# Will this change to a Trainium2 kernel pass its check?

The kernel runs 3 model parts in a row (t5enc, olmod, granited) on the 8 cores of one Trainium2 chip. It is written with Tile and Bass and kept as a source tree under src/, which a build step joins into one file. The check builds it, runs it in the instruction-level simulator with the race detector on, and compares the outputs with a reference. The source before the change passes.

## The change

~~~diff
--- a/src/olmod/consts.py
+++ b/src/olmod/consts.py
@@ -18,10 +18,11 @@
     rotation(L.nc, L.rot, L.const.ident_f[:], L.cols[:, 0:1], L.cols[:, 1:2], 64)
 def no_keys(L):
     L.nc.gpsimd.memset(L.kt_new[:], 0.0)
+def no_values(L):
+    L.nc.gpsimd.memset(L.v_new, 0.0)
 def masks(L):
     pool = L.nc.gpsimd
-    for t in (L.qm[:], L.v_new):
-        pool.memset(t, 0.0)
+    pool.memset(L.qm[:], 0.0)
     pool.memset(L.mask_a[:], NEG)
     pool.affine_select(
         out=L.mask_a[:], in_=L.mask_a[:], compare_op=ALU.not_equal, fill=0.0, base=0,
--- a/src/olmod/loads.py
+++ b/src/olmod/loads.py
@@ -3,7 +3,7 @@
 from src.common.rope import angle_moves
 from src.common.stream import Load
 from src.olmod.config import D, DC, DOWN_HOLDS, EARLY, FL, GATE_UP_HOLDS, GU, HD, HL, LANES, NG, NJ, NL, PIECE, SHORT
-from src.olmod.plan import results
+from src.olmod.plan import silu_tile
 def rows(L):
     ins, b, g = L.ins, L.row_b, L.row_g
     moves = angle_moves(b, ins, 64, 2)
@@ -15,22 +15,22 @@
     L.wqkv = [L.arena.tile(n, [128, DC * NL], BF16, at) for n, at in zip(("wq", "wk", "wv"), L.at_w)]
     srcs = (L.ins[n][:, :].rearrange("(p c) n -> p (c n)", p=128) for n in ("w_q", "w_k", "w_v"))
     L.stream.run("olmod_qkv", [Load(t, src, piece=SHORT, lanes=EARLY) for t, src in zip(L.wqkv, srcs)])
-    L.kc, L.vc = list(L.first_keys), []
-    flat = groups(L, "k_past")
-    L.stream.plain(*[Load(None, flat[:, n, :], t, piece=SHORT) for n, t in enumerate(L.kc)])
+    L.kc, L.vc = (list(spare) for spare in L.spare)
+    for name, tiles in (("k_past", L.kc), ("v_past", L.vc)):
+        flat = groups(L, name)
+        L.stream.plain(*[Load(None, flat[:, n, :], t, piece=SHORT) for n, t in enumerate(tiles)])
 def groups(L, name):
     return L.ins[name].rearrange("b h s e -> (b h s e)").rearrange("(g p f) -> p g f", g=NG, p=128)
-def cached(L, tiles, name, places, **how):
-    flat, loads = groups(L, name), []
-    for n, at in enumerate(places, len(tiles)):
+def cached(L, tiles, name, places, upto):
+    flat, loads, how = groups(L, name), [], dict(piece=SHORT, lanes=EARLY)
+    for n, at in zip(range(len(tiles), upto), places[len(tiles) - NG :]):
         tiles.append(t := L.arena.tile(f"{name}{n}", [128, NJ * HD], BF16, at))
         loads.append(Load(t, flat[:, n, :], **how))
     L.stream.run(f"olmod_{name}{len(tiles)}", loads)
 def keys(L, upto):
-    cached(L, L.kc, "k_past", L.at_keys[len(L.kc) : upto], piece=SHORT, lanes=EARLY)
+    cached(L, L.kc, "k_past", L.at_keys, upto)
 def values(L, upto):
-    how = dict(lanes=LANES) if upto == NG else dict(piece=SHORT, lanes=EARLY)
-    cached(L, L.vc, "v_past", L.at_values[len(L.vc) : upto], **how)
+    cached(L, L.vc, "v_past", L.at_values, upto)
 def output(L):
     L.wo = L.arena.tile("wo", [128, DC, NL], BF16, L.at_w[0])
     L.stream.run("olmod_wo", [Load(L.wo, by_partition(L.ins["w_o"]), piece=PIECE)])
@@ -65,6 +65,6 @@
     last = [part(f"d13{q}", [2, 512], 1, columns[:, :, q, :], None) for q in range(2)]
     L.wd[1][3] = [[last[q][:, n, :] for q in range(2)] for n in range(2)]
     L.stream.run("olmod_down", loads)
-    assert at == L.at_keys[-1], "behind values 0-7"
-    results(L)
+    assert at == L.at_values[-1], "behind values 3-10"
+    silu_tile(L)
 
--- a/src/olmod/plan.py
+++ b/src/olmod/plan.py
@@ -9,7 +9,6 @@
 W = 8 * KIB
 GROUP = 4 * KIB
 KT = NJ * 128 * 2
-FIRST = 3
 def allocate(L):
     a = L.arena
     L.v_dram = L.nc.dram_tensor("v_new_rows", [B, NL], BF16)
@@ -18,17 +17,14 @@
     early_rows(L, first)
     keys, tail = b.slots(GROUP, 6), c.slots(GROUP, 5)
     assert c.next == d.next, "zone d follows c"
-    key9, values, last = d.take(GROUP), d.slots(GROUP, 7), d.slots(GROUP, 2)
-    L.at_keys = [*[None] * FIRST, *keys, key9, *last]
-    L.at_values = [*values, *e.slots(GROUP, 4)]
+    d.take(GROUP)
+    L.at_keys, L.at_values = keys, d.slots(GROUP, 9)
     L.at_gate_up = [*L.at_w[1:], *keys[::2], tail[0], tail[2], tail[4]]
     over, spare = a.zone("c"), a.zone("g")
     L.kt_ring = Ring(a.tile, [*over.slots(KT, 4), *spare.slots(KT, 2)])
     L.kt_new, L.r_qk = over("kt_new", [NG, GP, SG]), over("r_qk", [2, B], F32)
+    results(L, e)
     landings(L, e)
-    e.take(2 * GROUP)
-    L.at_values.append(e.take(GROUP))
-    e.take(NG * HD * 2)
     masks(L, a.zone("h", 512))
     softmax(L, a.zone("g"))
     late_tiles(L, a.zone("g"), spare, a.zone("h", 512))
@@ -77,9 +73,9 @@
     at = z.next
     L.mt_all = z("mt_all", [DC, B])
     L.x1t = L.arena.tile("x1t", [128, DC, B], BF16, at)
-def results(L):
-    tile, at = L.arena.tile, L.at_values
-    L.x1n = tile("x1n", [B, N_CORES, NL], F32, at[7])
-    L.res = tile("res", [B, D], BF16, at[9])
-    L.sg = tile("sg", [B, 2, FL // 2], F32, L.at_keys[-1])
+def results(L, z):
+    L.x1n, L.res = z("x1n", [N_CORES, NL], F32, parts=B), z("res", [D], parts=B)
+    z.take(GROUP)
+def silu_tile(L):
+    L.sg = L.arena.tile("sg", [B, 2, FL // 2], F32, L.at_values[-1])
 
--- a/src/olmod/steps.py
+++ b/src/olmod/steps.py
@@ -66,6 +66,7 @@
         "new_values": lambda: qkv.project_v(L),
         "place_values": lambda: qkv.place_v(L),
         "no_keys": lambda: consts.no_keys(L),
+        "no_values": lambda: consts.no_values(L),
         "keys": lambda *groups: keys(L, *groups),
         "open_scores": lambda: attn.open_scores(L),
         "place_qk": lambda: qkv.finish_qk(L),
--- a/src/schedule.py
+++ b/src/schedule.py
@@ -24,21 +24,20 @@
     F01 X2 F02 F03 X3 O4 O5 X4 F04 X5
 """
 FEED_FORWARD = """
-    olmod.allocate olmod.load_qkv G1 D0 olmod.rows J0 G2 Z0 D1 olmod.load_keys:4 J1 G3 Z1 D2 olmod.x
-    W0 olmod.load_keys:6 J2 G4 W1 Z2 D3 olmod.load_keys:8 olmod.turn_x J3 olmod.rotation G5 W2 Z3
-    olmod.load_keys:12 olmod.load_values:7 olmod.queries J4 J5 olmod.squares olmod.gain olmod.masks
-    olmod.tables D4 olmod.new_values D5 olmod.no_keys olmod.place_values olmod.load_output
-    olmod.load_gate_up:2 W3
+    olmod.allocate olmod.load_qkv G1 D0 olmod.rows J0 G2 Z0 D1 olmod.load_keys:8 J1 G3 Z1 D2 I0
+    olmod.x W0 olmod.load_keys:9 J2 G4 Z2 D3 I1 W1 olmod.load_keys:10 olmod.turn_x J3 olmod.rotation
+    G5 Z3 olmod.load_keys:12 olmod.load_values:7 olmod.queries J4 J5 olmod.squares olmod.gain
+    olmod.masks olmod.tables D4 I2 W2 olmod.new_values D5 I3 olmod.no_keys W3 olmod.no_values
+    olmod.place_values olmod.load_values:12 olmod.load_output olmod.load_gate_up:2
 """
 KEYS = """
     olmod.rotate olmod.keys:0,1 olmod.place_qk olmod.keys:2 olmod.open_scores olmod.keys:3
-    olmod.scores:0 olmod.keys:4 Z:4,0,2 olmod.load_gate_up:3 olmod.keys:5 Z:4,2,4 olmod.keys:6
-    Z:4,4,6 olmod.keys:7 Z:4,6,8 olmod.scores:1 Z:5,0,3 olmod.load_gate_up:4 olmod.keys:8
-    olmod.load_gate_up:5 Z:5,3,5 olmod.keys:9 Z:5,5,8
+    olmod.scores:0 olmod.keys:4 Z:4,0,2 olmod.keys:5 Z:4,2,4 olmod.keys:6
+    Z:4,4,6 olmod.keys:7 olmod.load_gate_up:3 Z:4,6,8 olmod.scores:1 Z:5,0,3 olmod.keys:8
+    Z:5,3,5 olmod.keys:9 olmod.load_gate_up:4 Z:5,5,8 I4 I5
 """
 OLMOD = """
-    load_values:12 keys:10,11 scores:2 load_gate_up:8 t5enc.W4
-    t5enc.W5 values load_down
+    keys:10,11 load_gate_up:5 scores:2 load_gate_up:8 t5enc.W4 t5enc.W5 values load_down
     granited.allocate mix granited.vectors granited.load_early granited.constants output
     granited.own_gains granited.rope residual hidden down settle sum result
 """
@@ -58,7 +57,7 @@
     t5enc.open_layer(t5)
     ol.ss_all = plan.next_landing(t5, 2 * OLMOD_ROWS)
     ol.v_new = plan.done_rows(t5, [NEW_GROUPS, NEW_WIDTH])
-    ol.first_keys = [plan.spare(t5, n) for n in range(plan.SPARE)]
+    ol.spare = plan.spare(t5)
     run("t5enc", START)
     t5enc.late_constants(t5)
     with ex.block(plan.block(t5)):
--- a/src/t5enc/config.py
+++ b/src/t5enc/config.py
@@ -13,6 +13,7 @@
 N_SN, N_PB, N_PT = 2, 4, 8
 N_XY = 3
 N_HID = 3
+N_LAND = 3
 SSQ_GROUPS = ((0,), (1,), (2, 3), (4, 5))
 SPEC = {
     "w_q": (None, EVERY),
--- a/src/t5enc/down.py
+++ b/src/t5enc/down.py
@@ -2,8 +2,9 @@
 from src.common.evacuate import copier
 from src.common.exchange import SLICES
 from src.common.layout import span
+from src.common.order import after
 from src.common.routes import on_rank0
-from src.t5enc.config import D, DC, N_HID, NF
+from src.t5enc.config import D, DC, N_HID, N_LAND, NF, NT
 from src.t5enc.plan import out_view, part_out, part_view
 WIDE = 512
 def down(L, i):
@@ -14,7 +15,13 @@
             L.nc.tensor.matmul(bank[:], hid, w, start=j == 0, stop=j == NF - 1)
     for q, bank in enumerate(banks):
         copier(L.nc, q + 1)(part_out(L, i)[:, span(q, 1, WIDE)], bank[:])
-    L.ex.scatter(("part", i), part_view(L, i), part_out(L, i), SLICES)
+    key = ("part", i)
+    if i >= N_LAND:
+        mark = L.nc.gpsimd.memset(out_view(L, i)[0:1, 0, 0:1], 0.0)
+    L.ex.send(key, part_view(L, i), part_out(L, i), SLICES, how="rearrange")
+    if i >= N_LAND:
+        after(L.tc, L.ex.sent[key][-1], mark.ins.name, "rows i - 3 are done with")
+    L.ex.arrive(key, [part_view(L, i)])
 def residual(L, i):
     bank = L.sums_ring.bank()
     for m in range(DC // P):
@@ -29,7 +36,9 @@
         L.nc.vector.tensor_tensor(out if r == 7 else y, y if r else out, parts[:, r, :], ALU.add)
     if hi < 8:
         return
-    L.ex.gather(("out", i), out_view(L, i), out)
+    L.ex.send(("out", i), out_view(L, i), out)
+def arrive_out(L, i):
+    L.ex.arrive(("out", i), [out_view(L, i)], hold=i + N_LAND < NT)
 def store_out(L, i):
     rows = L.out[i * P : (i + 1) * P, :].rearrange("p (r c) -> p r c", r=8)
     on_rank0(L.tc, ENG.SP, lambda: L.nc.sync.dma_start(out=rows, in_=out_view(L, i)))
--- a/src/t5enc/plan.py
+++ b/src/t5enc/plan.py
@@ -2,18 +2,19 @@
 from src.common.base import F32, KIB, N_CORES, P
 from src.common.exchange import Block
 from src.t5enc.config import (
-    DC, DH, FC, HEADS, KT_D, N_HID, N_PB, N_PT, N_SN, N_XY, NF, NT, SSQ_GROUPS, STRIP, T, D,
+    DC, DH, FC, HEADS, KT_D, N_HID, N_LAND, N_PB, N_PT, N_SN, N_XY, NF, NT, SSQ_GROUPS, STRIP, T, D,
 )
 WK_O, XT_O, WQ_O, WV_O = 0, 8 * KIB, 32 * KIB, 40 * KIB
 MIX_O = 0
 PART_O = 24 * KIB
-SPARE_O, SPARE = 32 * KIB, 3
+SPARE_O = [at * KIB for at in (32, 36, 40, 12, 16, 20)]
 XYRAW_O = 44 * KIB
 LAND = 48 * KIB
 SN_O = 0
 PB_O = SN_O + N_SN * T * 4
 PT_O = PB_O + N_PB * T * 2
 OUT_O = 0
+SPARE_F = [at * KIB for at in (12, 16, 20)]
 JUNK_O = PT_O
 SCRATCH = PT_O + N_PT * T * 2
 def allocate(L):
@@ -77,13 +78,14 @@
 def xy_view(L, i):
     return L.xy[i][:].rearrange("p (r c) -> p r c", r=8)
 def part_view(L, i):
-    return cut(L.land, MIX_O + 4 * KIB * i, [8, DC])
+    return cut(L.land, MIX_O + 4 * KIB * (i % N_LAND), [8, DC])
 def part_out(L, i):
     return cut(L.land, PART_O + i % 2 * 4 * KIB, [D])
-def spare(L, n):
-    return cut(L.land, SPARE_O + 4 * KIB * n, [2 * KIB])
+def spare(L):
+    slots = lambda tile, places: [cut(tile, at, [2 * KIB]) for at in places]
+    return slots(L.land, SPARE_O), slots(L.scratch, SPARE_F)
 def out_view(L, i):
-    return cut(L.scratch, OUT_O + 4 * KIB * i, [8, DC])
+    return cut(L.scratch, OUT_O + 4 * KIB * (i % N_LAND), [8, DC])
 def done_rows(L, shape):
     return cut(L.scratch, OUT_O, shape)
 def out_rows(L, n):
--- a/src/t5enc/steps.py
+++ b/src/t5enc/steps.py
@@ -106,6 +106,7 @@
         "D": lambda i: down.down(L, i),
         "J": lambda i: down.residual(L, i),
         "Z": lambda i, *part: down.total(L, i, *part),
+        "I": lambda i: down.arrive_out(L, i),
         "W": lambda i: down.store_out(L, i),
     }
 def steps(L):
~~~

## Review

The change rotates part and out rows over three landing slots and hands six land and three scratch spare slots to key and value groups. What do send, arrive, hold and scatter do in src/common/exchange.py?

~~~text
$ cat -n src/common/exchange.py | sed -n '1,80p'
1	from contextlib import contextmanager
2	from typing import NamedTuple
3	from concourse import mybir
4	from src.common.base import GROUPS
5	from src.common.order import forget
6	SLOTS = "R p f -> S p R f"
7	ONE_ROW = "R p f -> S (R p) f"
8	SLICES = "R p (S f) -> S p R f"
9	class Block(NamedTuple):
10	    landings: list
11	    exchanges: int
12	class Exchange:
13	    def __init__(self, tc):
14	        self.tc, self.nc, self.cc = tc, tc.nc, None
15	        self.log = []
16	    @contextmanager
17	    def block(self, b):
18	        with self.tc.collective(replica_groups=GROUPS, shared_outs=b.landings, sems=b.exchanges) as self.cc:
19	            self.sem, self.owed, self.sent = {}, {}, {}
20	            yield self
21	            assert len(self.sem) == b.exchanges
22	        self.cc = None
23	    def _sem(self, key):
24	        if key not in self.sem:
25	            self.sem[key] = self.cc.sems[len(self.sem)]
26	        return self.sem[key]
27	    def send(self, key, dst, src, pattern=SLOTS, how="repeat"):
28	        inc = self.cc.remote_dma_broadcast_einops(dst, src, remote_sem=self._sem(key), **{how: pattern})
29	        self.owed[key] = self.owed.get(key, 0) + inc
30	        self.sent.setdefault(key, []).append(self.cc.last_trigger)
31	        self.log.append(self.cc.last_trigger.ins.name)
32	    def arrive(self, key, aps, hold=False):
33	        mark = self.cc.wait_inc(self.sem[key], self.owed[key], acquire=aps, block_collective=hold)
34	        self.log.append(mark.ins.name)
35	        return mark
36	    def gather(self, key, dst, src, pattern=SLOTS):
37	        self.send(key, dst, src, pattern)
38	        self.arrive(key, [dst])
39	        return dst
40	    def scatter(self, key, dst, src, pattern):
41	        self.send(key, dst, src, pattern, how="rearrange")
42	        self.arrive(key, [dst])
43	    def forget_own_send(self, key, inst):
44	        for trigger in self.sent[key]:
45	            forget(
46	                self.tc, inst, trigger, "the arrivals cover this core's own block",
47	                query=mybir.DependencyQuery.ANY_SYNC,
48	            )
49	    def settle(self, *sources):
50	        for t in sources:
51	            self.nc.gpsimd.memset(t[0:1, 0:1], 0.0)
~~~

send calls remote_dma_broadcast_einops and stores the trigger; arrive calls wait_inc with acquire and block_collective=hold. Hazards: remote writes into reused part or out rows before readers finish elsewhere; spare slots shared with live tiles; I and W order. What lies at each byte of land and scratch in src/t5enc/plan.py?

~~~text
$ cat -n src/t5enc/plan.py | sed -n '1,80p'
1	from src.common.arena import cut
2	from src.common.base import F32, KIB, N_CORES, P
3	from src.common.exchange import Block
4	from src.t5enc.config import (
5	    DC, DH, FC, HEADS, KT_D, N_HID, N_PB, N_PT, N_SN, N_XY, NF, NT, SSQ_GROUPS, STRIP, T, D,
6	)
7	WK_O, XT_O, WQ_O, WV_O = 0, 8 * KIB, 32 * KIB, 40 * KIB
8	MIX_O = 0
9	PART_O = 24 * KIB
10	SPARE_O, SPARE = 32 * KIB, 3
11	XYRAW_O = 44 * KIB
12	LAND = 48 * KIB
13	SN_O = 0
14	PB_O = SN_O + N_SN * T * 4
15	PT_O = PB_O + N_PB * T * 2
16	OUT_O = 0
17	JUNK_O = PT_O
18	SCRATCH = PT_O + N_PT * T * 2
19	def allocate(L):
20	    a = L.arena
21	    e, f = a.zone("e"), a.zone("f")
22	    L.land, L.scratch = e("land", [LAND // 2]), f("scratch", [SCRATCH // 2])
23	    L.w_qkv = [cut(L.land, o, [KT_D, DC]) for o in (WQ_O, WK_O, WV_O)]
24	    L.xt, L.xyraw = cut(L.land, XT_O, [KT_D, T]), cut(L.land, XYRAW_O, [2, T])
25	    L.junk = cut(L.scratch, JUNK_O, [D])
26	    x, xy = a.zone("b"), a.zone("b")
27	    L.x = [x(f"x{i}", [D]) for i in range(NT)]
28	    L.xy = [xy(f"xy{i}", [16 * P]) for i in range(NT)]
29	    weights, down = a.zone("d"), a.zone("c")
30	    L.w_g, L.w_u = weights("w_g", [KT_D, FC]), weights("w_u", [KT_D, FC])
31	    L.w_d = down("w_d", [NF, D])
32	    attention(L, a.zone("a"))
33	    strips, ffn = a.zone("g"), a.zone("g")
34	    L.bias = [strips(f"bias{h}", [STRIP]) for h in range(HEADS)]
35	    feed_forward(L, ffn, a.zone("h"))
36	def attention(L, z):
37	    L.w_o = z("w_o", [KT_D, DC])
38	    L.qt, L.kt = z("qt", [2, T]), z("kt", [2, T])
39	    L.rb = z("rb", [T], F32)
40	    L.xs, L.xres = z("xs", [NT, DC]), z("xres", [2, T])
41	    L.mixq = [z(f"mixq{n}", [DC]) for n in range(2)]
42	    L.mixt = [z(f"mixt{n}", [2 * P]) for n in range(2)]
43	    L.xyp = [z(f"xyp{n}", [2 * P]) for n in range(N_XY)]
44	    L.sq = [z(f"sq{n}", [2 * P]) for n in range(N_XY)]
45	    L.ssqcol = [z(f"ssqcol{n}", [32]) for n in range(2)]
46	    L.ssqrow = [z(f"ssqrow{n}", [32 * len(group)]) for n, group in enumerate(SSQ_GROUPS)]
47	    L.v = z("v", [NT, HEADS, DH + 1])
48	    L.flip = z("flip", [P])
49	    L.g_a, L.g_af, L.g_m = z("g_a", [KT_D]), z("g_af", [KT_D], F32), z("g_m", [2])
50	    L.ssx, L.rstd, L.split = z("ssx", [NT], F32), z("rstd", [NT], F32), z("split", [2 * NT])
51	    L.nmax = z("nmax", [2 * 2 * NT], F32)
52	    L.rinv = z("rinv", [NT, HEADS], F32)
53	    z.next = z.hi - 32
54	    L.mhalf = z("mhalf", [1], F32)
55	def feed_forward(L, z, sums):
56	    L.hid = [z(f"hid{n}", [NF * P]) for n in range(N_HID)]
57	    L.gu = [z(f"gu{n}", [2 * P]) for n in range(3)]
58	    L.gl = [z(f"gl{n}", [P]) for n in range(3)]
59	    L.rb2 = [z(f"rb2_{n}", [P], F32) for n in range(2)]
60	    L.sst = [z(f"sst{n}", [8 * 32]) for n in range(2)]
61	    L.outp = [z(f"outp{n}", [DC]) for n in range(3)]
62	    L.sum = z("sum", [DC], F32)
63	    L.ssq2, L.rstd2, L.split2 = z("ssq2", [8 * NT], F32), z("rstd2", [NT], F32), z("split2", [2 * NT])
64	    L.ssq = [sums(f"ssq_in{n}", [8 * 32 * len(group)]) for n, group in enumerate(SSQ_GROUPS)]
65	    L.colf, L.rowf = sums("colf", [32], F32), sums("rowf", [32], F32)
66	def attention_banks(L):
67	    a = L.arena
68	    L.pt_bank, (L.o_bank,), L.s = a.fixed("t5enc exps"), a.fixed("t5enc products"), a.fixed("t5enc scores", 1024)
69	    L.ring = a.banks("t5enc attention")
70	def block(L):
71	    free = [L.land[:, 0 : XT_O // 2], L.scratch[:, SCRATCH // 2 - 16 :]]
72	    return Block([*free, *(t[:] for t in (*L.xy, *L.ssq))], 4 * NT + len(SSQ_GROUPS) + 1)
73	def next_landing(L, n):
74	    return cut(L.ssq[0], 0, [n], F32)[0:N_CORES]
75	def mix_view(L, i):
76	    return cut(L.land, MIX_O + 4 * KIB * i, [8, 2 * P])
77	def xy_view(L, i):
78	    return L.xy[i][:].rearrange("p (r c) -> p r c", r=8)
79	def part_view(L, i):
80	    return cut(L.land, MIX_O + 4 * KIB * i, [8, DC])
~~~

Each send keeps its trigger and each arrive acquires its aps. What order do FEED_FORWARD and KEYS give to the steps G, D, J, Z and W before the change in src/schedule.py?

~~~text
$ cat -n src/schedule.py | sed -n '1,80p'
1	from src.common.handover import keep_rows
2	from src.common.order import see_all
3	from src.common.script import Runner
4	from src.granited import steps as granited
5	from src.granited.config import B as GRANITED_ROWS
6	from src.olmod import steps as olmod
7	from src.olmod.config import B as OLMOD_ROWS
8	from src.olmod.config import HD as NEW_WIDTH
9	from src.olmod.config import NG as NEW_GROUPS
10	from src.t5enc import plan
11	from src.t5enc import steps as t5enc
12	START = """
13	    B6 T0 U0 B1 T1 U1 B1 K0 T2 R0 K1 E0 R1 U2 E1 T3 K2 R2 E2 U3 T4 K3 R3 U4 E3 T5 K4 R4 K5 E4 U5
14	    R5 E5 Q0 V0
15	"""
16	ATTENTION = """
17	    S0 Q2 S1 Q1 P0 V5 S2 V1 P1 V4 S3 V3 P2 S4 V2 P3 S5 A0 Q3 A1 N0 P4 M0 A2 P5 S6 Q4 S7 A3 N1
18	    Q5 P6 M1 S8 A4 Y0 P7 A5 S9 N2 O0 P8 A6 X0 S10 H1 A7 M2 N3 P9 S11 O1
19	"""
20	LAST_ATTENTION = """
21	    A8 M3 A9 N4 P10 Y3 P11 X1 M4 A10 A11 F00 N5 O2 O3 M5
22	"""
23	FIRST_HIDDEN = """
24	    F01 X2 F02 F03 X3 O4 O5 X4 F04 X5
25	"""
26	FEED_FORWARD = """
27	    olmod.allocate olmod.load_qkv G1 D0 olmod.rows J0 G2 Z0 D1 olmod.load_keys:4 J1 G3 Z1 D2 olmod.x
28	    W0 olmod.load_keys:6 J2 G4 W1 Z2 D3 olmod.load_keys:8 olmod.turn_x J3 olmod.rotation G5 W2 Z3
29	    olmod.load_keys:12 olmod.load_values:7 olmod.queries J4 J5 olmod.squares olmod.gain olmod.masks
30	    olmod.tables D4 olmod.new_values D5 olmod.no_keys olmod.place_values olmod.load_output
31	    olmod.load_gate_up:2 W3
32	"""
33	KEYS = """
34	    olmod.rotate olmod.keys:0,1 olmod.place_qk olmod.keys:2 olmod.open_scores olmod.keys:3
35	    olmod.scores:0 olmod.keys:4 Z:4,0,2 olmod.load_gate_up:3 olmod.keys:5 Z:4,2,4 olmod.keys:6
36	    Z:4,4,6 olmod.keys:7 Z:4,6,8 olmod.scores:1 Z:5,0,3 olmod.load_gate_up:4 olmod.keys:8
37	    olmod.load_gate_up:5 Z:5,3,5 olmod.keys:9 Z:5,5,8
38	"""
39	OLMOD = """
40	    load_values:12 keys:10,11 scores:2 load_gate_up:8 t5enc.W4
41	    t5enc.W5 values load_down
42	    granited.allocate mix granited.vectors granited.load_early granited.constants output
43	    granited.own_gains granited.rope residual hidden down settle sum result
44	"""
45	GRANITED = """
46	    x load:0 tables first_x keys:0,0,1,2 project:0 attend:0 out:0
47	    load:1 mlp:0 tables keys:1,0 down:0 next:1 keys:1,1,2,3 project:1 attend:1 out:1
48	    load:2 mlp:1 tables keys:2,0 down:1 next:2 keys:2,1,2,3 project:2 attend:2 out:2
49	    mlp:2 down:2
50	"""
51	def program(kit, t5, ol, gr):
52	    ex, arena = kit.ex, kit.arena
53	    run = Runner({
54	        "t5enc": t5enc.steps(t5),
55	        "olmod": olmod.steps(ol) | {"x": lambda: keep_rows(kit.nc, plan.out_rows(t5, OLMOD_ROWS), ol.xn[:])},
56	        "granited": granited.steps(gr) | {"x": lambda: granited.take_x(gr, ol.res[0:GRANITED_ROWS, :])},
57	    })
58	    t5enc.open_layer(t5)
59	    ol.ss_all = plan.next_landing(t5, 2 * OLMOD_ROWS)
60	    ol.v_new = plan.done_rows(t5, [NEW_GROUPS, NEW_WIDTH])
61	    ol.first_keys = [plan.spare(t5, n) for n in range(plan.SPARE)]
62	    run("t5enc", START)
63	    t5enc.late_constants(t5)
64	    with ex.block(plan.block(t5)):
65	        plan.attention_banks(t5)
66	        run("t5enc", ATTENTION)
67	        t5.ring = arena.banks("t5enc last attention")
68	        run("t5enc", LAST_ATTENTION)
69	        t5.ring = arena.banks("t5enc first hidden")
70	        run("t5enc", FIRST_HIDDEN)
71	        t5.ring, t5.down_ring, t5.sums_ring = (arena.banks(f"t5enc {n}") for n in ("ffn", "down", "sums"))
72	        run("t5enc", FEED_FORWARD)
73	        run("t5enc", KEYS)
74	    with ex.block(ol.block):
75	        run("olmod", OLMOD)
76	    with ex.block(gr.block):
77	        run("granited", GRANITED)
78	        see_all(kit.tc, kit.nc.sync, kit.stream.log, ex.log)
79	        run("granited", "finish")
~~~

plan.py places mix i at land 4 KiB times i, part_out from 24 KiB, the old spares from 32 KiB, and overlays x and xy in zone b; schedule.py gives the old step order. Which bytes do landings and later tiles take in src/olmod/plan.py?

~~~text
$ cat -n src/olmod/plan.py | sed -n '1,80p'
1	from src.common.arena import Ring
2	from src.common.base import BF16, F32, KIB, N_CORES, bytes_of
3	from src.common.exchange import Block
4	from src.common.memory import ALIGN
5	from src.olmod.config import (
6	    B, D, DC, FH, FL, GP, HC, HD, HL, NG, NJ, NJ1, NL, NR, NT, PAIRS, SG,
7	)
8	from src.olmod.rows import ROW
9	W = 8 * KIB
10	GROUP = 4 * KIB
11	KT = NJ * 128 * 2
12	FIRST = 3
13	def allocate(L):
14	    a = L.arena
15	    L.v_dram = L.nc.dram_tensor("v_new_rows", [B, NL], BF16)
16	    first, b, c, d, e = (a.zone(z) for z in "abcde")
17	    L.at_w = first.slots(W, 3)
18	    early_rows(L, first)
19	    keys, tail = b.slots(GROUP, 6), c.slots(GROUP, 5)
20	    assert c.next == d.next, "zone d follows c"
21	    key9, values, last = d.take(GROUP), d.slots(GROUP, 7), d.slots(GROUP, 2)
22	    L.at_keys = [*[None] * FIRST, *keys, key9, *last]
23	    L.at_values = [*values, *e.slots(GROUP, 4)]
24	    L.at_gate_up = [*L.at_w[1:], *keys[::2], tail[0], tail[2], tail[4]]
25	    over, spare = a.zone("c"), a.zone("g")
26	    L.kt_ring = Ring(a.tile, [*over.slots(KT, 4), *spare.slots(KT, 2)])
27	    L.kt_new, L.r_qk = over("kt_new", [NG, GP, SG]), over("r_qk", [2, B], F32)
28	    landings(L, e)
29	    e.take(2 * GROUP)
30	    L.at_values.append(e.take(GROUP))
31	    e.take(NG * HD * 2)
32	    masks(L, a.zone("h", 512))
33	    softmax(L, a.zone("g"))
34	    late_tiles(L, a.zone("g"), spare, a.zone("h", 512))
35	    L.kt, L.wg, L.wu = {}, [], []
36	    L.tp, L.ps = a.banks("olmod transposes"), a.banks("olmod")
37	def early_rows(L, z):
38	    L.xn = z("xn", [D], parts=B)
39	    L.at_vn = z.next
40	    L.row_b, L.row_g = z("row_b", [6, 128], parts=1), z("row_g", [2, NL], parts=1)
41	    L.rot = z("rot", [128], F32)
42	    L.xt = z("xt", [DC, B])
43	    L.sq = z("sq", [2 * HL, B])
44	    L.ss_mine = z("ss_mine", [2 * B], F32, parts=1)
45	    L.at_qt = z.next
46	    L.qkg, L.qk_rot = z("qkg", [2 * HL, B], F32), z("qk_rot", [2 * HL, B], F32)
47	def aligned(L, z, name, shape, dtype):
48	    return L.arena.tile(name, shape, dtype, z.take(-(-bytes_of(shape[1:], dtype) // ALIGN) * ALIGN))
49	def landings(L, z):
50	    tile = lambda name, width, dtype: aligned(L, z, name, [B, N_CORES, width], dtype)
51	    L.a_all, L.b_all = tile("a_all", NL, BF16), tile("b_all", ROW, F32)
52	    L.z_all, L.d_all = tile("z_all", NL, BF16), tile("d_all", ROW, F32)
53	    every = (L.a_all, L.b_all, L.z_all, L.d_all)
54	    L.block = Block([t[:] for t in every], len(every))
55	def masks(L, z):
56	    L.mask_a = z("mask_a", [NT, GP])
57	    L.qm = z("qm", [NR, NT, 32])
58	    L.mask_b = z("mask_b", [5, GP, SG])
59	    L.perm_f, L.perm = z("perm_f", [NR, NT, GP], F32), z("perm", [NR, NT, GP])
60	    L.cols = z("cols", [6], F32)
61	    L.eps = z("eps", [1], F32)
62	def softmax(L, z):
63	    L.mx, L.shift, L.sums = z("mx", [5], F32), z("shift", [1], F32), z("sums", [5], F32)
64	    L.e, L.et = z("e", [NJ1 * 128]), z("et", [NJ1, PAIRS])
65	    L.den, L.rden = z("den", [1], F32), z("rden", [PAIRS], F32)
66	    assert z.next <= L.arena.zones["g"][0] + 2 * KT
67	def late_tiles(L, keys, z, over_masks):
68	    sent = lambda zone, name, width, dtype: aligned(L, zone, name, [B, width], dtype)
69	    L.a_mine, L.b_mine = sent(over_masks, "a_mine", NL, BF16), sent(over_masks, "b_mine", ROW, F32)
70	    L.d_mine, L.z_mine = sent(over_masks, "d_mine", ROW, F32), sent(keys, "z_mine", D, BF16)
71	    L.hid = [keys(f"hid{k}", [HC], parts=B) for k in range(2)]
72	    L.hidt = [keys(f"hidt{k}", [FH, B]) for k in range(2)]
73	    L.mixt, L.diag = keys("mixt", [HL, B]), keys("diag", [B], parts=B)
74	    L.ss_a, L.r_a, L.ss_m = (keys(n, [1], F32, B) for n in ("ss_a", "r_a", "ss_m"))
75	    L.gains = z("gains", [2, NL], parts=B)
76	    L.junk = [z(f"junk{n}", [128], parts=B) for n in range(2)]
77	    at = z.next
78	    L.mt_all = z("mt_all", [DC, B])
79	    L.x1t = L.arena.tile("x1t", [128, DC, B], BF16, at)
80	def results(L):
~~~

src/t5enc/plan.py showed mix, part and out views as cuts of land and scratch. Which engines read and write them in down, residual and total of src/t5enc/down.py?

~~~text
$ cat -n src/t5enc/down.py | sed -n '1,50p'
1	from src.common.base import ALU, ENG, P
2	from src.common.evacuate import copier
3	from src.common.exchange import SLICES
4	from src.common.layout import span
5	from src.common.routes import on_rank0
6	from src.t5enc.config import D, DC, N_HID, NF
7	from src.t5enc.plan import out_view, part_out, part_view
8	WIDE = 512
9	def down(L, i):
10	    banks = [L.down_ring.bank() for _ in range(D // WIDE)]
11	    for j in range(NF):
12	        for q, bank in enumerate(banks):
13	            hid, w = L.hid[i % N_HID][:, span(j, 1)], L.w_d[:, j, span(q, 1, WIDE)]
14	            L.nc.tensor.matmul(bank[:], hid, w, start=j == 0, stop=j == NF - 1)
15	    for q, bank in enumerate(banks):
16	        copier(L.nc, q + 1)(part_out(L, i)[:, span(q, 1, WIDE)], bank[:])
17	    L.ex.scatter(("part", i), part_view(L, i), part_out(L, i), SLICES)
18	def residual(L, i):
19	    bank = L.sums_ring.bank()
20	    for m in range(DC // P):
21	        L.nc.tensor.matmul(
22	            bank[:, span(m, 1)], L.xyraw[:, m, span(i, 1)], L.const.ident[:],
23	            start=m == 0, stop=m == 1, skip_group_check=True,
24	        )
25	    L.nc.scalar.copy(L.outp[i % 3][:], bank[:, 0:DC])
26	def total(L, i, lo=0, hi=8):
27	    parts, out, y = part_view(L, i), L.outp[i % 3][:], L.sum[:]
28	    for r in range(lo, hi):
29	        L.nc.vector.tensor_tensor(out if r == 7 else y, y if r else out, parts[:, r, :], ALU.add)
30	    if hi < 8:
31	        return
32	    L.ex.gather(("out", i), out_view(L, i), out)
33	def store_out(L, i):
34	    rows = L.out[i * P : (i + 1) * P, :].rearrange("p (r c) -> p r c", r=8)
35	    on_rank0(L.tc, ENG.SP, lambda: L.nc.sync.dma_start(out=rows, in_=out_view(L, i)))
~~~

down.py showed that total adds on the vector engine and sends. How do wait_inc, block_collective, shared_outs and last_trigger behave in the library, and where are they?

~~~text
$ grep -rnE 'block_collective|shared_outs|last_trigger|def wait_inc|def remote_dma_broadcast_einops' lib/concourse
(library or docs, not printed)
~~~

What do the wait_inc lines of lib/concourse/tile.py do with acquire, data_deps_only and block_collective?

~~~text
$ cat -n lib/concourse/tile.py | sed -n '727,806p'
(library or docs, not printed)
~~~

For one of a collective's own semaphores, an executed wait holds that same collective's later sends, and this core's later accesses of the acquire buffers wait for the arrivals. Which elements does out_rows give to olmod.x, against the one element that the new mark writes?

~~~text
$ cat -n src/t5enc/plan.py | sed -n '79,100p'
79	def part_view(L, i):
80	    return cut(L.land, MIX_O + 4 * KIB * i, [8, DC])
81	def part_out(L, i):
82	    return cut(L.land, PART_O + i % 2 * 4 * KIB, [D])
83	def spare(L, n):
84	    return cut(L.land, SPARE_O + 4 * KIB * n, [2 * KIB])
85	def out_view(L, i):
86	    return cut(L.scratch, OUT_O + 4 * KIB * i, [8, DC])
87	def done_rows(L, shape):
88	    return cut(L.scratch, OUT_O, shape)
89	def out_rows(L, n):
90	    return out_view(L, 0)[0:n].rearrange("b r c -> b (r c)")
91	def ssq_group(i):
92	    return next(n for n, group in enumerate(SSQ_GROUPS) if i in group)
93	def ssq_view(L, i):
94	    n = ssq_group(i)
95	    view = L.ssq[n][:].rearrange("p (r k c) -> p r k c", r=8, c=32)
96	    return view[:, :, SSQ_GROUPS[n].index(i), :]
~~~

out_rows reads out 0 from partition 0 on, which includes the mark's element. Which arm and which engine does on_rank0 give to the store of the out rows?

~~~text
$ cat -n src/common/routes.py | sed -n '1,40p'
1	from src.common.base import N_CORES
2	ARMS = 512
3	def on_rank0(tc, engine, do):
4	    for arm in tc.SwitchCoreId([engine], n=ARMS):
5	        if arm.logical % N_CORES == 0:
6	            do()
~~~

The store is one SP transfer on rank 0. How do load_gate_up and load_down use at_gate_up, at_values and lanes?

~~~text
$ cat -n src/olmod/loads.py | sed -n '1,72p'
1	from src.common.base import BF16
2	from src.common.layout import by_block, by_partition, by_tile
3	from src.common.rope import angle_moves
4	from src.common.stream import Load
5	from src.olmod.config import D, DC, DOWN_HOLDS, EARLY, FL, GATE_UP_HOLDS, GU, HD, HL, LANES, NG, NJ, NL, PIECE, SHORT
6	from src.olmod.plan import results
7	def rows(L):
8	    ins, b, g = L.ins, L.row_b, L.row_g
9	    moves = angle_moves(b, ins, 64, 2)
10	    for k, name in ((2, "g_qn"), (4, "g_kn")):
11	        moves.append((b, b[:, k : k + 2, :], ins[name][:].rearrange("(o h e) -> o h e", o=1, h=HL)))
12	    moves += [(g, g[:, k, :], ins[name][:].unsqueeze(0)) for k, name in enumerate(("g_a2", "g_m2"))]
13	    L.stream.vectors("olmod_rows", moves)
14	def qkv(L):
15	    L.wqkv = [L.arena.tile(n, [128, DC * NL], BF16, at) for n, at in zip(("wq", "wk", "wv"), L.at_w)]
16	    srcs = (L.ins[n][:, :].rearrange("(p c) n -> p (c n)", p=128) for n in ("w_q", "w_k", "w_v"))
17	    L.stream.run("olmod_qkv", [Load(t, src, piece=SHORT, lanes=EARLY) for t, src in zip(L.wqkv, srcs)])
18	    L.kc, L.vc = list(L.first_keys), []
19	    flat = groups(L, "k_past")
20	    L.stream.plain(*[Load(None, flat[:, n, :], t, piece=SHORT) for n, t in enumerate(L.kc)])
21	def groups(L, name):
22	    return L.ins[name].rearrange("b h s e -> (b h s e)").rearrange("(g p f) -> p g f", g=NG, p=128)
23	def cached(L, tiles, name, places, **how):
24	    flat, loads = groups(L, name), []
25	    for n, at in enumerate(places, len(tiles)):
26	        tiles.append(t := L.arena.tile(f"{name}{n}", [128, NJ * HD], BF16, at))
27	        loads.append(Load(t, flat[:, n, :], **how))
28	    L.stream.run(f"olmod_{name}{len(tiles)}", loads)
29	def keys(L, upto):
30	    cached(L, L.kc, "k_past", L.at_keys[len(L.kc) : upto], piece=SHORT, lanes=EARLY)
31	def values(L, upto):
32	    how = dict(lanes=LANES) if upto == NG else dict(piece=SHORT, lanes=EARLY)
33	    cached(L, L.vc, "v_past", L.at_values[len(L.vc) : upto], **how)
34	def output(L):
35	    L.wo = L.arena.tile("wo", [128, DC, NL], BF16, L.at_w[0])
36	    L.stream.run("olmod_wo", [Load(L.wo, by_partition(L.ins["w_o"]), piece=PIECE)])
37	def gate_up(L, upto):
38	    loads = []
39	    for n in range(len(L.wg + L.wu) // (2 * GU), upto):
40	        m, parts = ("gu"[n % 2], (L.wg, L.wu)[n % 2])
41	        src = by_block(L.ins[("w_gate", "w_up")[n % 2]], GU)
42	        t = L.arena.tile(f"{m}{n // 2}", [128, 2, GU, FL], BF16, L.at_gate_up[n])
43	        for k in range(2):
44	            parts += [t[:, k, j, :] for j in range(GU)]
45	            hold = 0 if k else GATE_UP_HOLDS.get(n, 0)
46	            loads.append(Load(t, src[2 * (n // 2) + k], t[:, k], piece=PIECE, hold=hold, lanes=LANES))
47	    L.stream.run(f"olmod_gate_up{upto}", loads)
48	def down(L):
49	    pairs, tail = by_block(L.ins["w_down"], 2), by_tile(L.ins["w_down"])
50	    L.wd, L.wd_tiles = [[None] * 4 for _ in range(2)], [[], []]
51	    at, loads = L.at_values[0], []
52	    holds = iter(DOWN_HOLDS)
53	    def part(name, shape, half, src, piece=PIECE):
54	        nonlocal at
55	        L.wd_tiles[half].append(t := L.arena.tile(name, [128, *shape], BF16, at))
56	        at += shape[0] * shape[1] * 2
57	        loads.append(Load(t, src, piece=piece, hold=next(holds)))
58	        return t
59	    for half, f0, src in ((0, 0, pairs[0]), (0, 2, pairs[1]), (1, 0, pairs[2]), (1, 2, tail[:, 6:7, :])):
60	        t = part(f"d{half}{f0}", src.shape[1:], half, src)
61	        for f in range(src.shape[1]):
62	            cols = t[:, f, :].rearrange("p (n q k) -> p n q k", n=2, q=2)
63	            L.wd[half][f0 + f] = [[cols[:, n, q, :] for q in range(2)] for n in range(2)]
64	    columns = tail[:, 7, :].rearrange("p (n q k) -> p n q k", n=2, q=2)
65	    last = [part(f"d13{q}", [2, 512], 1, columns[:, :, q, :], None) for q in range(2)]
66	    L.wd[1][3] = [[last[q][:, n, :] for q in range(2)] for n in range(2)]
67	    L.stream.run("olmod_down", loads)
68	    assert at == L.at_keys[-1], "behind values 0-7"
69	    results(L)
~~~

load_gate_up takes places by n, so n 2 lies over groups 6 and 7, n 3 over 8 and 9, n 4 over 10 and 11. Which steps of src/t5enc read xy, mix and junk, and how late?

~~~text
$ grep -rnE 'L\.(junk|xy|x|xyraw)\b|(xy|mix)_view|part_out\(|SPARE|"[A-Z]": lambda' src/t5enc
src/t5enc/down.py:16:        copier(L.nc, q + 1)(part_out(L, i)[:, span(q, 1, WIDE)], bank[:])
src/t5enc/down.py:17:    L.ex.scatter(("part", i), part_view(L, i), part_out(L, i), SLICES)
src/t5enc/down.py:22:            bank[:, span(m, 1)], L.xyraw[:, m, span(i, 1)], L.const.ident[:],
src/t5enc/plan.py:10:SPARE_O, SPARE = 32 * KIB, 3
src/t5enc/plan.py:24:    L.xt, L.xyraw = cut(L.land, XT_O, [KT_D, T]), cut(L.land, XYRAW_O, [2, T])
src/t5enc/plan.py:25:    L.junk = cut(L.scratch, JUNK_O, [D])
src/t5enc/plan.py:27:    L.x = [x(f"x{i}", [D]) for i in range(NT)]
src/t5enc/plan.py:28:    L.xy = [xy(f"xy{i}", [16 * P]) for i in range(NT)]
src/t5enc/plan.py:72:    return Block([*free, *(t[:] for t in (*L.xy, *L.ssq))], 4 * NT + len(SSQ_GROUPS) + 1)
src/t5enc/plan.py:75:def mix_view(L, i):
src/t5enc/plan.py:77:def xy_view(L, i):
src/t5enc/plan.py:78:    return L.xy[i][:].rearrange("p (r c) -> p r c", r=8)
src/t5enc/plan.py:81:def part_out(L, i):
src/t5enc/plan.py:84:    return cut(L.land, SPARE_O + 4 * KIB * n, [2 * KIB])
src/t5enc/steps.py:15:    nc.scalar.activation(out=L.junk[:, 0:1], in_=L.const.zeros[:, 0:1], func=ACTF.Exp)
src/t5enc/steps.py:42:        "B": lambda n: idle(L.nc, L.ring.bank(), L.const.zeros, n),
src/t5enc/steps.py:43:        "T": lambda i: qkv.transpose_x(L, i),
src/t5enc/steps.py:44:        "U": lambda i: qkv.row_stats(L, i),
src/t5enc/steps.py:45:        "R": lambda i: stats.row_broadcast(L, L.split[:, 2 * i : 2 * i + 2], L.rb[:, span(i, 1)]),
src/t5enc/steps.py:47:        "E": lambda i: evacs.pop(0)(),
src/t5enc/steps.py:48:        "Q": lambda i: qkv.project_qk(L, 0, i)(),
src/t5enc/steps.py:49:        "V": lambda b: qkv.project_v(L, b)(),
src/t5enc/steps.py:59:        L.ex.arrive(("mix", i), [plan.mix_view(L, i)], hold)
src/t5enc/steps.py:62:        L.ex.send(("mix", i), plan.mix_view(L, i), L.mixt[i % 2][:])
src/t5enc/steps.py:68:        "A": lambda u: attn.attend(L, u),
src/t5enc/steps.py:69:        "N": lambda i: attn.normalize(L, i),
src/t5enc/steps.py:71:        "H": lambda i: arrive_mix(i, hold=True),
src/t5enc/steps.py:72:        "Y": lambda i: wo.residual_t(L, i),
src/t5enc/steps.py:73:        "V": lambda b: qkv.project_v(L, b)(),
src/t5enc/steps.py:74:        "Q": lambda i: qkv.project_qk(L, 0, i)(),
src/t5enc/steps.py:75:        "O": lambda i: wo.project_o(L, i),
src/t5enc/steps.py:76:        "X": lambda i: wo.send_xy(L, i),
src/t5enc/steps.py:104:        "F": lambda ij: up(*divmod(ij, 10)),
src/t5enc/steps.py:106:        "D": lambda i: down.down(L, i),
src/t5enc/steps.py:107:        "J": lambda i: down.residual(L, i),
src/t5enc/steps.py:108:        "Z": lambda i, *part: down.total(L, i, *part),
src/t5enc/steps.py:109:        "W": lambda i: down.store_out(L, i),
src/t5enc/ffn.py:5:from src.t5enc.plan import ssq_group, xy_view
src/t5enc/ffn.py:9:    xy = xy_view(L, i)
src/t5enc/ffn.py:38:    pe, dve = {NF: [L.w_g, L.w_u, L.xy[i]]}, {NF: [*banks, rb2]}
(48 lines in all)
~~~

The printed part of the grep shows a junk write at src/t5enc/steps.py line 15, over scratch byte 12288, where value group 0 now lies. Does the hidden step of src/t5enc/ffn.py read any xy tile but its own, now that group 7 is loaded over xy1 before G3?

~~~text
$ cat -n src/t5enc/ffn.py | sed -n '1,60p'
1	from src.common.base import ACTF, P
2	from src.common.evacuate import times
3	from src.common.matmul import accumulate
4	from src.t5enc.config import KT_D, N_HID, NF, NT
5	from src.t5enc.plan import ssq_group, xy_view
6	from src.t5enc.stats import ffn_columns
7	N_BANKS = 3
8	def gate_and_up(L, i, j, bank):
9	    xy = xy_view(L, i)
10	    for half, w in ((0, L.w_g), (1, L.w_u)):
11	        pairs = [(w[:, k, j * P : (j + 1) * P], xy[:, k // 2, k % 2 * P : (k % 2 + 1) * P]) for k in range(KT_D)]
12	        last = accumulate(L.nc, bank[:, half * P : (half + 1) * P], pairs)
13	    return last
14	def scale(L, gu, bank, rb2):
15	    return times(
16	        L.nc,
17	        gu[:].rearrange("p (h t) -> p h t", h=2),
18	        bank[:, 0 : 2 * P].rearrange("p (h t) -> p h t", h=2),
19	        rb2[:].unsqueeze(1).broadcast_to([P, 2, P]),
20	    )
21	def gelu(L, g, gu):
22	    return L.nc.scalar.activation(out=g[:], in_=gu[:, 0:P], func=ACTF.Gelu_apprx_tanh)
23	def multiply(L, i, j, g, gu):
24	    return times(L.nc, L.hid[i % N_HID][:, j * P : (j + 1) * P], g[:], gu[:, P : 2 * P])
25	def ffn_up(L, i, j):
26	    bank = L.ring.bank()
27	    gate_and_up(L, i, j, bank)
28	    n = NF * i + j
29	    gu, g = L.gu[n % 3], L.gl[n % 3]
30	    def activate():
31	        scale(L, gu, bank, L.rb2[i % 2])
32	        gelu(L, g, gu)
33	    return activate, lambda: multiply(L, i, j, g, gu)
34	def ffn_unit(L, i):
35	    nc = L.nc
36	    banks = [L.ring.bank() for _ in range(N_BANKS)]
37	    rb2, c = L.rb2[i % 2], L.ffn_counters
38	    pe, dve = {NF: [L.w_g, L.w_u, L.xy[i]]}, {NF: [*banks, rb2]}
39	    mul = {NF: [*L.gu, *L.gl, L.hid[i % N_HID]]}
40	    if i + 1 < NT:
41	        mul[3] = [L.ssq[ssq_group(i + 1)], L.sst[(i + 1) % 2]]
42	    with c.section(pe=pe, dve=dve, act={NF: []}, mul=mul):
43	        for j in range(NF):
44	            if j >= N_BANKS:
45	                c.wait(nc.tensor, "dve", j - N_BANKS + 1)
46	            c.step(gate_and_up(L, i, j, banks[j % N_BANKS]), "pe")
47	        for j in range(NF + 1):
48	            if j < NF:
49	                gu = L.gu[j % 3]
50	                if j >= 3:
51	                    c.wait(nc.vector, "mul", j - 2)
52	                c.wait(nc.vector, "pe", j + 1)
53	                c.step(scale(L, gu, banks[j % N_BANKS], rb2), "dve")
54	                c.wait(nc.scalar, "dve", j + 1)
55	                c.step(gelu(L, L.gl[j % 3], gu), "act")
56	            if j == 3 and i + 1 < NT:
57	                ffn_columns(L, i + 1)
58	            if j > 0:
59	                c.wait(nc.vector, "act", j)
60	                n = j - 1
~~~

Line 9 of ffn.py shows that unit i reads xy i, so group 7 over xy1 conflicts with no later unit. Left likely, not read: bodies of residual and mlp in olmod, and the simulator's treatment of the SP switch. Does the changed kernel pass?

## Verdict

1. The change rotates part and out rows over three 4 KiB slots, and keeps keys 0-5 in land and values 0-2 in scratch at 12-24 KiB. Separate slots guarded the rows before.
2. Part slots: I0, I1, I2 execute (hold) ahead of D3, D4, D5. A peer sends out i-3 after its adds read part i-3, so the slot is free everywhere.
3. Out slots, the weightiest risk: rank 0's W reads and keep_rows on every core must end before peers send out i. The mark overlaps both reads at partition 0, element 0; part i's trigger follows the mark, and a peer's total i needs part i from every core. Closed, if the join after the SP switch is tracked, which is likely.
4. v_new shares slot 0 with out 3; no_values follows I3 and W3, place_values follows it. Closed.
5. Spare bytes: mix 3-5 and the exps are used before FEED_FORWARD, and the junk write at src/t5enc/steps.py line 15 comes before it too. The olmod landings open after keys 0-9.
6. Zone b: group 6+n lies over xy n, read by F00 to F04 for n 0 and by Gn from n 1 on; each load follows these reads. Gate-up 2, 3, 4 follow keys 7, 9, 11. x1n, res and sg keep their old bytes.

Forecast: passes.

## The check

~~~text
tile_stack_t5enc_olmod_granited.py: 50 modules, 2216 lines
Relative error of output 0 in the simulator: 4.475e-03
Relative error of output 1 in the simulator: 6.725e-03
Relative error of output 2 in the simulator: 7.580e-03
1 passed
~~~

## What the pass rests on

The check passed with three outputs within 7.580e-03. The trace left as likely the wait of the mark for rank 0's store. The executed waits I0 to I2 cover arrivals, while the mark alone was traced as covering W0 to W2. Without the mark, does any other order keep the peers' out 3 to 5 behind these stores?

The memset in src/t5enc/down.py waits for the local readers of out i-3, among them rank 0's store on SP, and the edge from it to the trigger of part i passes that wait to the peers, which send out i after part i has arrived. Without memset and edge, I0 to I2 still prove that the peers' totals are done, but nothing that was read orders the stores W0 to W2 before the peers' writes of out 3 to 5 into the same slots. The race detector should report a remote write against the read of a store.

~~~diff
--- a/src/t5enc/down.py
+++ b/src/t5enc/down.py
@@ -16,11 +16,7 @@
     for q, bank in enumerate(banks):
         copier(L.nc, q + 1)(part_out(L, i)[:, span(q, 1, WIDE)], bank[:])
     key = ("part", i)
-    if i >= N_LAND:
-        mark = L.nc.gpsimd.memset(out_view(L, i)[0:1, 0, 0:1], 0.0)
     L.ex.send(key, part_view(L, i), part_out(L, i), SLICES, how="rearrange")
-    if i >= N_LAND:
-        after(L.tc, L.ex.sent[key][-1], mark.ins.name, "rows i - 3 are done with")
     L.ex.arrive(key, [part_view(L, i)])
 def residual(L, i):
     bank = L.sums_ring.bank()
~~~

Data race: the build passes, and the race detector stops rank 0 in the simulator with a RaceCondition between a store's read of scratch at out slot 0, 1 or 2 and a peer's broadcast of out 3, 4 or 5.

~~~text
tile_stack_t5enc_olmod_granited.py: 50 modules, 2212 lines
E   concourse.bass_interp.WorkerRaceCondition: Worker process crashed during simulation: 1 (exit code 1)
E   Worker 1 raised bass_rust.RaceCondition: Multi-core race on scratch_108: prior op issued by core 0, current op issued by core 1 (detected on core 0)
E   WRITE(scratch_108) without proper synchronization with prior op READ(scratch_108) that updates DMAHW7_88 to 32, but this WRITE only waited on DMAHW7_88 >= 0. The prior op is SDMA packets on HWDGE queue of SP (qSPDynamicHW) engines 0,1,2,3,4,5,6,7,8,9,10,11,12,13,14,15 (#38 on engine 0).
E   Prior Instruction I-2803 :  SP DMACopy wait:S[DMAHW7_88]>=16 out=[dt.bfloat16@out_0_set:[[2048, 128], [1, 2048]]] in=[dt.bfloat16@scratch_108_set:[[12288, 128], [1, 2048]]] queue=qSPDynamicHW mode=Copy oob_is_err=True cce_op=AluOpType.bypass single_packet=False ant_dge_precooked=True  update:S[DMAHW7_88]+=16 layer=timed_kernel
E   Current Instruction I-3446 :  PL RemoteDMABroadcastHostgenTriggerAnt wait:S[DVE_88]>=195 out=[dt.bfloat16@scratch_108_set:[[12288, 128], [1, 2048]]] in=[dt.bfloat16@outp0_174_set:[[256, 128], [1, 256]]] contiguous_bytes=512 remote_sem=140 remote_sem_name=collective_23_88 local_sem_update=SyncUpdate(sync_type='semaphore', id=174, ant_name='DMAHOSTGEN0_88', update_mode='sem-add-imm', update_value=16, update_reg=None) src_stride_d=0 src_stride_i=262144 src_stride_j=0 dst_stride_s=512 dst_stride_i=262144 dst_stride_j=0 dim_i=128 dim_j=1 dst_shared=False cce=0 cce_dtype=0 replica_group_size=8 port_peer_only=False  layer=timed_kernel
E   Prior READ AP: PhysicalAccessPattern(ap=[[12288, 128], [1, 2048]], offset=0, dtype=dt.bfloat16, dynamic_ap_info=None, memref='scratch_108', memsetref='scratch_108_set', shape_register=None, bass_ap=None)
E   Current WRITE AP: PhysicalAccessPattern(ap=[[12288, 128], [1, 256]], offset=256, dtype=dt.bfloat16, dynamic_ap_info=None, memref='scratch_108', memsetref='scratch_108_set', shape_register=None, bass_ap=None)
E   Shadow view of prior READ:1389
E   Shadow view of current WRITE:1344
E   Prior Instruction Traceback:
E     File "test_sim_stack_t5enc_olmod_granited.py", line 1161, in test_tile_stack_t5enc_olmod_granited
E       _rtest()
E     File "test_sim_stack_t5enc_olmod_granited.py", line 867, in test_tile_stack_t5enc_olmod_granited
E       _ret = tile_stack_t5enc_olmod_granited_kernel(tc, ins, outs)
E     File "src/main.py:17, in tile_stack_t5enc_olmod_granited_kernel
E       schedule__program(kit, *(common_kit__Layer(kit, name, ins, out) for name, out in zip(SPECS, outs)))
E     File "src/schedule.py:71, in schedule__program
E       run("t5enc", schedule__FEED_FORWARD)
E     File "src/common/script.py:9, in __call__
E       self.tables[other or layer][name](*(int(n) for n in numbers.split(",") if n))
E     File "src/t5enc/steps.py:110, in <lambda>
E       "W": lambda i: t5enc_down__store_out(L, i),
E     File "src/t5enc/down.py:40, in t5enc_down__store_out
E       common_routes__on_rank0(L.tc, common_base__ENG.SP, lambda: L.nc.sync.dma_start(out=rows, in_=t5enc_plan__out_view(L, i)))
E     File "src/common/routes.py:6, in common_routes__on_rank0
E       do()
E     File "src/t5enc/down.py:40, in <lambda>
E       common_routes__on_rank0(L.tc, common_base__ENG.SP, lambda: L.nc.sync.dma_start(out=rows, in_=t5enc_plan__out_view(L, i)))
E   Current Instruction Traceback:
E     File "test_sim_stack_t5enc_olmod_granited.py", line 1161, in test_tile_stack_t5enc_olmod_granited
E       _rtest()
E     File "test_sim_stack_t5enc_olmod_granited.py", line 867, in test_tile_stack_t5enc_olmod_granited
E       _ret = tile_stack_t5enc_olmod_granited_kernel(tc, ins, outs)
E     File "src/main.py:17, in tile_stack_t5enc_olmod_granited_kernel
E       schedule__program(kit, *(common_kit__Layer(kit, name, ins, out) for name, out in zip(SPECS, outs)))
E     File "src/schedule.py:71, in schedule__program
E       run("t5enc", schedule__FEED_FORWARD)
E     File "src/common/script.py:9, in __call__
E       self.tables[other or layer][name](*(int(n) for n in numbers.split(",") if n))
E     File "src/t5enc/steps.py:108, in <lambda>
...
E     File "concourse/tile.py", line 989, in remote_dma_broadcast_einops
E     File "concourse/bass.py", line 830, in remote_dma_broadcast_einops
1 failed
~~~

## Why

For i from 3 on, src/t5enc/down.py writes from Pool one element of out_view(i), in the slot that the store of out i - 3 reads, and adds an edge from that memset to the trigger of part i. Peers add the parts of all cores before sending out i, so a held part also holds their writes. With memset and edge removed, the race detector raised RaceCondition: core 1's broadcast from outp0 wrote scratch at offset 256, inside slot 0, against core 0's SP store reading that slot. The runs isolate neither memset from edge nor the executed waits I0 to I2, and the report names only the store, not keep_rows. In these runs, out rows held with a slot each and with three shared slots plus memset and edge; three shared slots without the pair failed.

Read before the verdict: src/common/exchange.py:1-80, src/t5enc/plan.py:1-80, src/schedule.py:1-80, src/olmod/plan.py:1-80, src/t5enc/down.py:1-50, lib/concourse/tile.py:727-806, src/t5enc/plan.py:79-100, src/common/routes.py:1-40, src/olmod/loads.py:1-72, src/t5enc/ffn.py:1-60.
